# Will this change to a Trainium2 kernel pass its check?

The kernel runs 3 model parts in a row (gemma1b, dsv2, olmo1) on the 8 cores of one Trainium2 chip. It is written with Tile and Bass and kept as a source tree under src/, which a build step joins into one file. The check builds it, runs it in the instruction-level simulator with the race detector on, and compares the outputs with a reference. The source before the change passes.

## The change

~~~diff
--- a/src/common/setup.py
+++ b/src/common/setup.py
@@ -24,12 +24,12 @@
     t.where = nc.inline_tensor(tables.positions(), "positions32")
     return t
 def load_first(nc, ins, c, t):
-    nc.sync.dma_start(c.ident32[:], t.tables[:, 0:128])
     nc.scalar.preload_act_table_set(LOG_EXP)
+    nc.scalar.dma_start(t.grow0[:9, :], ins["gemma1b_g_a"].rearrange("(r d) -> r d", d=128))
+def load_gains(nc, ins, t):
     for name, (first, rows, _, _) in GAINS.items():
-        if first < LATER:
-            dst = t.grow[first - 9 : first - 9 + rows, :] if first else t.grow0[:9, :]
-            nc.scalar.dma_start(dst, ins[name].rearrange("(r d) -> r d", d=128))
+        if 0 < first < LATER:
+            nc.scalar.dma_start(t.grow[first - 9 : first - 9 + rows, :], ins[name].rearrange("(r d) -> r d", d=128))
 def load_own(nc, ins, c, t, pid):
     for i, name in enumerate(("cos", "sin")):
         mine = ins["gemma1b_" + name].rearrange("(j c) d -> c j d", c=8)[bass.ds(pid, 1), :, :]
--- a/src/common/stream.py
+++ b/src/common/stream.py
@@ -9,7 +9,8 @@
         self.ticks += 1
     def gate(self):
         self.need = self.ticks
-    def batch(self, *loads):
+    def batch(self, *loads, queue=None):
+        queue = queue or self.tc.nc.sync
         sem = self.sems[self.turn % self.DEPTH]
         tensors = list({id(load[0]): load[0] for load in loads}.values())
         with self.tc.tile_critical(name=f"load{self.turn}", done={(sem, 16 * len(loads)): [t[:] for t in tensors]}):
@@ -17,7 +18,7 @@
                 self.tc.nc.sync.wait_ge(self.pace, self.need)
                 self.need = 0
             for tensor, source, *dst in loads:
-                self.tc.nc.sync.dma_start(dst[0] if dst else tensor[:], source).then_inc(sem, 16)
+                queue.dma_start(dst[0] if dst else tensor[:], source).then_inc(sem, 16)
         self.turn += 1
     def run(self, batches):
         for loads in batches:
--- a/src/gemma1b/queries.py
+++ b/src/gemma1b/queries.py
@@ -9,9 +9,8 @@
         for part in range(2):
             for k in range(TILES):
                 last = nc.tensor.matmul(b[5 + part][:, :Q], m.wq[:, k, 128 * part : 128 * part + 128], m.hq[:, :, k, :], start=k == 0, stop=k == TILES - 1)
-                if part + k == 0:
-                    env.stream.tick()
             ready.append(s.pe.up(last))
+        env.stream.tick()
         lo, hi = b[5][:, :Q], b[6][:, :Q]
         view = lambda ap: ap.rearrange("p (c t) -> p c t", c=8)
         order = lambda ap: ap.rearrange("p (t c) -> p c t", c=8)
--- a/src/schedule.py
+++ b/src/schedule.py
@@ -49,11 +49,14 @@
         tail(env, g, d, o, outs)
 def gemma_attention(env, g, d, t):
     nc, tc, stream = env.nc, env.tc, env.stream
+    nc.sync.dma_start(env.c.ident32[:], t.tables[:, 0:128])
     setup.load_first(nc, env.ins, env.c, t)
+    *first, wo = g_layer.attention_loads(env, g)
+    for load in first:
+        stream.batch(*load, queue=nc.scalar)
+    setup.load_gains(nc, env.ins, t)
     pid = nc.sync.partition_id()
     g_entry.load(nc, env.ins, g, pid)
-    *first, wo = g_layer.attention_loads(env, g)
-    stream.run(first)
     setup.load_own(nc, env.ins, env.c, t, pid)
     with Round(tc, [g.hq[:], g.kvall[:], g.ysums[:], g.hall0[:], g.hall1[:]]) as r:
         g_entry.root(env, g)
~~~

## Review

The diff rewrites Stream.batch, moves the tick in queries.py and issues the first loads on nc.scalar while the pace wait stays on nc.sync. This look asks how src/common/stream.py defines sems, DEPTH, pace, tick, gate and run, since the diff's second hunk edits batch there.

~~~text
$ cat -n src/common/stream.py | sed -n '1,40p'
1	class Stream:
2	    DEPTH = 8
3	    def __init__(self, tc):
4	        self.tc, self.turn = tc, 0
5	        self.sems = [tc.alloc_semaphore(f"stream{i}") for i in range(self.DEPTH)]
6	        self.pace, self.ticks, self.need = tc.alloc_semaphore("pace"), 0, 0
7	    def tick(self):
8	        self.tc.nc.tensor.nop().then_inc(self.pace, 1)
9	        self.ticks += 1
10	    def gate(self):
11	        self.need = self.ticks
12	    def batch(self, *loads):
13	        sem = self.sems[self.turn % self.DEPTH]
14	        tensors = list({id(load[0]): load[0] for load in loads}.values())
15	        with self.tc.tile_critical(name=f"load{self.turn}", done={(sem, 16 * len(loads)): [t[:] for t in tensors]}):
16	            if self.need:
17	                self.tc.nc.sync.wait_ge(self.pace, self.need)
18	                self.need = 0
19	            for tensor, source, *dst in loads:
20	                self.tc.nc.sync.dma_start(dst[0] if dst else tensor[:], source).then_inc(sem, 16)
21	        self.turn += 1
22	    def run(self, batches):
23	        for loads in batches:
24	            self.batch(*loads)
25	def pieces(tensor, source, cuts, dst=None):
26	    dst = tensor[:] if dst is None else dst
27	    edges = [0, *cuts, source.shape[1]]
28	    return [(tensor, source[:, a:z, :], dst[:, a:z, :]) for a, z in zip(edges, edges[1:])]
~~~

Lines 1-24 answer it: DEPTH is 8, sems rotate by turn, tick is a nc.tensor nop incrementing pace, and gate makes the next batch wait on nc.sync. Who calls gate, tick and batch, and in what order, decides whether the moved tick or the new queue can block. This look asks what src/schedule.py, the diff's last hunk, shows of that order.

~~~text
$ cat -n src/schedule.py | sed -n '1,80p'
1	import src.dsv2.attn_out as d_attn_out
2	import src.dsv2.entry as d_entry
3	import src.dsv2.ffn as d_ffn
4	import src.dsv2.fold as d_fold
5	import src.dsv2.keys as d_keys
6	import src.dsv2.latent as d_latent
7	import src.dsv2.layer as d_layer
8	import src.dsv2.mix as d_mix
9	import src.dsv2.output as d_output
10	import src.dsv2.plan as d_plan
11	import src.dsv2.queries as d_queries
12	import src.dsv2.scores as d_scores
13	import src.gemma1b.attn_out as g_attn_out
14	import src.gemma1b.entry as g_entry
15	import src.gemma1b.ffn as g_ffn
16	import src.gemma1b.fold as g_fold
17	import src.gemma1b.keys as g_keys
18	import src.gemma1b.layer as g_layer
19	import src.gemma1b.mix as g_mix
20	import src.gemma1b.output as g_output
21	import src.gemma1b.plan as g_plan
22	import src.gemma1b.queries as g_queries
23	import src.gemma1b.scores as g_scores
24	import src.olmo1.cache as o_cache
25	import src.olmo1.entry as o_entry
26	import src.olmo1.layer as o_layer
27	import src.olmo1.mix as o_mix
28	import src.olmo1.output as o_output
29	import src.olmo1.plan as o_plan
30	import src.olmo1.scores as o_scores
31	import src.olmo1.token as o_token
32	from src.common import setup
33	from src.common.consts import GELU, LOG_EXP, SILU
34	from src.common.env import Env
35	from src.common.exchange import Round, on_rank0
36	def run(tc, ins, outs, stack):
37	    nc = tc.nc
38	    env = Env(tc, ins, stack)
39	    g = env.arena.lay("gemma", g_plan.TABLE)
40	    d = env.arena.lay("dsv2", d_plan.TABLE)
41	    o = env.arena.lay("olmo", o_plan.TABLE)
42	    t = setup.place(nc, env.arena)
43	    with tc.manual_schedule():
44	        gemma_attention(env, g, d, t)
45	        gemma_ffn(env, g, d)
46	        dsv2_attention(env, d, g, o)
47	        dsv2_out(env, d, g, o)
48	        dsv2_ffn(env, d, o)
49	        tail(env, g, d, o, outs)
50	def gemma_attention(env, g, d, t):
51	    nc, tc, stream = env.nc, env.tc, env.stream
52	    setup.load_first(nc, env.ins, env.c, t)
53	    pid = nc.sync.partition_id()
54	    g_entry.load(nc, env.ins, g, pid)
55	    *first, wo = g_layer.attention_loads(env, g)
56	    stream.run(first)
57	    setup.load_own(nc, env.ins, env.c, t, pid)
58	    with Round(tc, [g.hq[:], g.kvall[:], g.ysums[:], g.hall0[:], g.hall1[:]]) as r:
59	        g_entry.root(env, g)
60	        setup.fill_norm(nc, env.lanes, env.arena, env.c, t)
61	        g_entry.run(env, g)
62	        r.scatter(0, g.hmine[:])
63	        setup.fill_first(nc, env.lanes, env.arena, env.c, t)
64	        g_keys.run(env, g)
65	        r.gather(1, g.kvo[:])
66	        setup.load_rest(nc, env.ins, env.c, t)
67	        setup.mask(nc, env.lanes, env.c, t)
68	        g_queries.run(env, g)
69	        stream.gate()
70	        stream.batch(*wo)
71	        lifts = g_layer.lift_loads(env, g)
72	        stream.run([load] for load in lifts[:2])
73	        g_scores.run(env, g)
74	        g_mix.run(env, g)
75	        r.scatter(2, g.yhead[:])
76	        g_attn_out.run(env, g)
77	        stream.gate()
78	        more = d_layer.attention_loads(env, d)
79	        stream.batch(lifts[2])
80	        stream.batch(more["w_lift"], more["w_o"][0])
~~~

Lines 44-80 answer it: stream.gate() at line 69 follows g_queries.run at line 68, then wo and two lift loads go out. The setup loads named in the diff now issue around the weight batches. This look asks how src/common/setup.py places tables, grow0 and grow, and which functions read or overwrite them.

~~~text
$ cat -n src/common/setup.py | sed -n '1,80p'
1	import numpy as np
2	from concourse import bass, mybir
3	from src.common.arena import BF16, F32, WEIGHT, half
4	from src.common.consts import ALU, FAR, GAINS, LATER, LOG_EXP, ROWS
5	from src.common import tables
6	I32 = mybir.dt.int32
7	AT = WEIGHT + 138496
8	TEMPS = {
9	    "grow": (AT, [128, 128], BF16),
10	    "grow0": (AT + 11520, [128, 128], BF16),
11	    "key1": (AT + 256, [128, 8, 48], I32),
12	    "late": (AT + 8448, [128, 2, 384], F32),
13	    "own": (AT + 3328, [128, 2, 128], BF16),
14	    "query": (AT + 7424, [128, 2, 2, 128], BF16),
15	    "turns": (AT + 3840, [128, 256], F32),
16	    "grow2": (AT + 4864, [128, 128], BF16),
17	    "key2": (AT + 5120, [128, 8, 32], I32),
18	    "cs2": (AT + 6144, [128, 2, 2, 32], BF16),
19	    "cs2r": (AT + 6400, [128, 2, 2, 4, 32], BF16),
20	}
21	def place(nc, arena):
22	    t = arena.lay("setup", TEMPS)
23	    t.tables = nc.inline_tensor(np.concatenate([tables.identity(), tables.quarter_turn(32), tables.quarter_turn(64)], axis=1), "tables32")
24	    t.where = nc.inline_tensor(tables.positions(), "positions32")
25	    return t
26	def load_first(nc, ins, c, t):
27	    nc.sync.dma_start(c.ident32[:], t.tables[:, 0:128])
28	    nc.scalar.preload_act_table_set(LOG_EXP)
29	    for name, (first, rows, _, _) in GAINS.items():
30	        if first < LATER:
31	            dst = t.grow[first - 9 : first - 9 + rows, :] if first else t.grow0[:9, :]
32	            nc.scalar.dma_start(dst, ins[name].rearrange("(r d) -> r d", d=128))
33	def load_own(nc, ins, c, t, pid):
34	    for i, name in enumerate(("cos", "sin")):
35	        mine = ins["gemma1b_" + name].rearrange("(j c) d -> c j d", c=8)[bass.ds(pid, 1), :, :]
36	        nc.sync.dma_start(t.own[:48, i, :], mine.rearrange("o j d -> (o j) d"))
37	        tiles = ins["gemma1b_" + name].rearrange("(s k p) d -> s p k d", s=2, p=96)
38	        nc.sync.dma_start(t.query[:96, i, :, :], tiles[bass.ds(pid % 2, 1), :, :, :].rearrange("o p k d -> (o p) k d"))
39	    nc.sync.dma_start(c.pos[:, 2:6], t.where[:, bass.ds(pid * 4 + 2, 4)])
40	def load_rest(nc, ins, c, t):
41	    nc.gpsimd.iota(t.key1[:], [[1, 8], [8, 48]], base=0, channel_multiplier=0)
42	    nc.gpsimd.dma_start(t.turns[:], t.tables[:, 128:384])
43	    nc.gpsimd.dma_start(c.pos[:, 0:2], t.where[:, 0:2])
44	    for name, (first, rows, _, _) in GAINS.items():
45	        if first >= LATER:
46	            at = first - LATER
47	            nc.gpsimd.dma_start(t.grow2[at : at + rows, :], ins[name].rearrange("(r d) -> r d", d=128))
48	    for row, name in ((92, "olmo1_cos"), (93, "olmo1_sin")):
49	        for at in (0, 64):
50	            nc.gpsimd.dma_start(t.grow2[row - LATER : row - LATER + 1, at : at + 64], ins[name][:, :])
51	    for i, name in enumerate(("cos", "sin")):
52	        tiles = ins["dsv2_" + name].rearrange("(j q c) d -> c j q d", q=2, c=4)
53	        for k in range(4):
54	            nc.gpsimd.dma_start(t.cs2[32 * k : 32 * k + 32, i, :, :], tiles[k, :, :, :])
55	def gains(nc, dve, c, got, first, last):
56	    for at, count, added, factor in [*GAINS.values(), (92, 2, 0.0, 1.0)]:
57	        if first <= at < last:
58	            dve.up(nc.vector.tensor_scalar(c.gain[:, at : at + count], got[:, at - first : at - first + count], added, factor, ALU.add, ALU.mult))
59	def fill_norm(nc, lanes, arena, c, t):
60	    bank = arena.banks[1]
61	    with lanes.section("setup.norm", [c.ident, c.gain, t.grow0, bank]) as s:
62	        rows = s.pe.up(nc.tensor.transpose(half(bank)[:, 0:9], t.grow0[:9, :], c.ident[:9, :9]))
63	        nc.vector.wait_ge(s.pe.sem, rows)
64	        gains(nc, s.dve, c, half(bank), 0, 9)
65	def fill_first(nc, lanes, arena, c, t):
66	    b = arena.banks
67	    uses = [c.ident, c.gain, c.cos1, c.sin1, c.cosq, c.sinq, t.grow, t.own, t.query, b[0], b[2]]
68	    with lanes.section("setup", uses) as s:
69	        pe, act, dve = s.pe, s.act, s.dve
70	        count = LATER - 9
71	        rows = pe.up(nc.tensor.transpose(half(b[0])[:, 0:count], t.grow[:count, :], c.ident[:count, :count]))
72	        for i in range(2):
73	            last = nc.tensor.transpose(half(b[2])[:, 64 * i : 64 * i + 48], t.own[:48, i, :], c.ident[:48, :48])
74	            for k in range(2):
75	                at = 128 + 192 * i + 96 * k
76	                last = nc.tensor.transpose(half(b[2])[:, at : at + 96], t.query[:96, i, k, :], c.ident[:96, :96])
77	        own = pe.up(last)
78	        nc.scalar.wait_ge(pe.sem, own)
79	        nc.scalar.copy(c.cos1[:], half(b[2])[:, 0:48])
80	        nc.scalar.copy(c.sin1[:], half(b[2])[:, 64:112])
~~~

Lines 7-20 answer the placing of grow and grow0: TEMPS puts grow at AT, grow0 at AT + 11520 and own at AT + 3328, with AT equal to WEIGHT + 138496. Hazard one is gains or norms landing on bytes of a live weight. This look asks where the tiles of g_plan.TABLE, named at src/schedule.py line 39, lie against those offsets.

~~~text
$ cat -n src/gemma1b/plan.py | sed -n '1,60p'
1	from src.common.arena import BF16, F32, WEIGHT as W, WORK as A
2	TABLE = {
3	    "wk": (W, [128, 9, 256], BF16),
4	    "wv": (W + 4608, [128, 9, 256], BF16),
5	    "wq": (W + 9216, [128, 9, 256], BF16),
6	    "wo": (W + 13824, [128, 2, 1152], BF16),
7	    "gate": (W + 22080, [128, 9, 864], BF16),
8	    "up": (W + 37632, [128, 9, 864], BF16),
9	    "down": (W + 53184, [128, 7, 1152], BF16),
10	    "xo": (A, [128, 1152], BF16),
11	    "xt": (A + 2304, [128, 9, 48], F32),
12	    "sq": (A + 4032, [128, 9, 48], BF16),
13	    "xg": (A + 4896, [128, 9, 48], F32),
14	    "rs": (A + 49600, [128, 48], F32),
15	    "kprod": (A + 6624, [128, 4, 48], F32),
16	    "ksq": (A + 7392, [128, 2, 48], BF16),
17	    "krs": (A + 7584, [128, 48], F32),
18	    "kvo": (A + 7776, [128, 4, 48], BF16),
19	    "kvall": (A + 8160, [128, 8, 4, 48], BF16),
20	    "hmine": (A + 11232, [128, 8, 9, 24], BF16),
21	    "hq": (A + 39712, [128, 8, 9, 24], BF16),
22	    "vt": (A + 47008, [128, 2, 384], BF16),
23	    "v": (A + 43168, [128, 3, 256], BF16),
24	    "qprod": (A + 15168, [128, 4, 192], F32),
25	    "qsq": (A + 18240, [128, 2, 192], BF16),
26	    "qrs": (A + 19008, [128, 192], F32),
27	    "qt": (A + 19776, [128, 2, 192], BF16),
28	    "sm": (A + 20544, [128, 2, 384], F32),
29	    "p": (A + 23616, [128, 2, 384], BF16),
30	    "inv": (A + 25152, [128, 192], F32),
31	    "qraw": (A + 25920, [128, 2, 192], F32),
32	    "kraw": (A + 27456, [128, 2, 48], F32),
33	    "pt": (A + 28224, [128, 3, 192], BF16),
34	    "st": (A + 29376, [128, 16], F32),
35	    "mix": (A + 29440, [128, 2, 192], BF16),
36	    "yhead": (A + 15168, [128, 8, 9, 24], BF16),
37	    "ysums": (A + 49792, [128, 8, 9, 24], BF16),
38	    "t": (A + 30208, [128, 9, 48], F32),
39	    "h20": (A + 31936, [128, 5, 48], BF16),
40	    "h21": (A + 32416, [128, 4, 48], BF16),
41	    "x1": (A + 45280, [128, 9, 48], F32),
42	    "hall0": (A + 32800, [128, 8, 5, 48], BF16),
43	    "hall1": (A + 36640, [128, 8, 4, 48], BF16),
44	    "act": (A, [128, 3, 256], F32),
45	    "hida": (A + 3072, [128, 7, 256], BF16),
46	    "hidb": (A + 52096, [128, 7, 128], BF16),
47	    "parta": (A + 6912, [128, 8, 9, 32], BF16),
48	    "partb": (A, [128, 8, 9, 16], BF16),
49	    "sumsa": (A + 20544, [128, 8, 9, 32], BF16),
50	    "sumsb": (A + 49792, [128, 8, 9, 16], BF16),
51	    "fold": (A + 11520, [128, 9, 32], F32),
52	    "fsq": (A + 12672, [128, 9, 32], BF16),
53	    "nat": (A + 26304, [128, 1152], BF16),
54	}
~~~

src/schedule.py lines 55, 71 and 72 take the loads from g_layer. Hazard two is the count and length of the batches on nc.scalar and the reuse of the tiles by wo and the lifts after the moved tick. This look asks which tensors attention_loads and lift_loads in src/gemma1b/layer.py fill.

~~~text
$ cat -n src/gemma1b/layer.py | sed -n '1,50p'
1	from src.common.stream import pieces
2	from src.gemma1b.config import HIDDEN_TILES
3	def rows(env, name):
4	    return env.ins["gemma1b_" + name].rearrange("(k p) n -> p k n", p=128)
5	def attention_loads(env, m):
6	    return [[(w, rows(env, name))] for w, name in ((m.wk, "w_k"), (m.wv, "w_v"), (m.wq, "w_q"), (m.wo, "w_o"))]
7	def lift_loads(env, m):
8	    return [(m.gate, rows(env, "w_gate")), *pieces(m.up, rows(env, "w_up"), (6,))]
9	def lower_loads(env, m):
10	    down = env.ins["gemma1b_w_down"]
11	    full = len(HIDDEN_TILES) - 1
12	    tail = HIDDEN_TILES[-1][1]
13	    body = down[: 128 * full, :].rearrange("(k p) n -> p k n", p=128)
14	    return [[(m.down, body, m.down[:, :full, :]), (m.down, down[128 * full :, :], m.down[:tail, full, :])]]
~~~

layer.py lines 5-8 give one tile per batch, wk, wv, wq and wo. plan.py lines 3-9 put these four and gate, up and down at separate offsets up to W + 69312 (53184 plus 7 * 1152 * 2), under AT at 138496; hazard one closes for gemma's own weights. Hazard two: does src/gemma1b/queries.py, which the diff edits, tick before anything that the gated wo load could feed?

~~~text
$ cat -n src/gemma1b/queries.py | sed -n '1,45p'
1	from src.common.consts import gain
2	from src.common import heads
3	from src.gemma1b.config import QUERIES as Q, TILES
4	def run(env, m):
5	    nc, lanes, c, b = env.nc, env.lanes, env.c, env.banks
6	    uses = [m.hq, m.wq, m.qprod, m.qraw, m.qsq, m.qrs, m.qt, c.ones, c.gain, c.eps, c.cosq, c.sinq, b[5], b[6], b[7]]
7	    with lanes.section("gemma.queries", uses) as s:
8	        ready = []
9	        for part in range(2):
10	            for k in range(TILES):
11	                last = nc.tensor.matmul(b[5 + part][:, :Q], m.wq[:, k, 128 * part : 128 * part + 128], m.hq[:, :, k, :], start=k == 0, stop=k == TILES - 1)
12	                if part + k == 0:
13	                    env.stream.tick()
14	            ready.append(s.pe.up(last))
15	        lo, hi = b[5][:, :Q], b[6][:, :Q]
16	        view = lambda ap: ap.rearrange("p (c t) -> p c t", c=8)
17	        order = lambda ap: ap.rearrange("p (t c) -> p c t", c=8)
18	        counts, raws = heads.leave(nc, s, m.qsq, m.qraw, lo, hi, gain(c, "gemma1b_g_qn"), ready)
19	        half = lambda i: view(m.qraw[:, i, :])
20	        turned = heads.turn(nc, s, half(0), half(1), order(c.cosq[:]), order(c.sinq[:]), lambda i: view(m.qprod[:, i, :]), raws)
21	        total = heads.totals(nc, s, c.ones, b[7][:, :Q], m.qsq, counts)
22	        heads.finish(nc, s, m.qt, lambda i: m.qprod[:, i, :], m.qrs[:], b[7][:, :Q], total, turned, c.eps[:, 1:2])
~~~

Lines 9-14 answer it: part + k is 0 once, so one tick per section before and after; the new nop follows the last wq matmul, inside the section and with no read of wo between. Hazard three: batches now start on nc.scalar, yet sems serve again at turn 8. Where does lib/concourse implement tile_critical's done argument, used in stream.py line 15?

~~~text
$ grep -rnE 'def tile_critical|done\b.*=|def manual_schedule|class .*Critical|def tile_.*sem|dma_queue|hwdge|num_dma_sem' lib/concourse
(library or docs, not printed)
~~~

That grep pointed to lib/concourse/tile_rust.pyi lines 667-673 and 849-854 for manual_schedule and tile_critical. Hazard three is still open: turn 8 comes back to the semaphore of turn 0, which nc.scalar now fills. What does the stub say about how a done semaphore counts, which engine may increment it, and what holds a reader?

~~~text
$ cat -n lib/concourse/tile_rust.pyi | sed -n '845,915p'
(library or docs, not printed)
~~~

Stub lines 849-855 show only the signature: done maps a semaphore and a count to access patterns, and sync_engine is optional. How done counts is not shown. Hazard three still turns on that, so this look asks what docs says of done= and of a semaphore filled again from another engine's queue.

~~~text
$ grep -rnE 'done=|`done`|second section|two queues|different queues|same queue|other queue|another queue' docs
(library or docs, not printed)
~~~

The grep pointed to docs/trainium-docs/programming-models/02-tile.md lines 135-160: counts in done= are taken from a section's entry, and sections may share a semaphore. Hazard three, src/common/stream.py line 13, needs more: does Tile order a shared semaphore's later section itself, and does any rule there break when the tick lies inside the queries section?

~~~text
$ cat -n docs/trainium-docs/programming-models/02-tile.md | sed -n '116,165p'
(library or docs, not printed)
~~~

Tile doc lines 147-157 answer it for sections with done=: listed values count from the section's entry, a body instruction is held back by earlier work on any tensor it touches, and this core's increments of a listed semaphore wait for the count of the section before; these lines name no exception for another queue, so sem reuse at turn 8 looks ordered. Nothing in lines 116-164 forbids the tick. Hazard four: is GAINS' entry at 0 the gemma1b_g_a of nine rows, and who else uses tick, grow0, ident32 and load_first?

~~~text
$ grep -rnE 'LATER =|_g_[a-z]+": \(|GAINS =|ident32|grow0|load_first|load_gains|\.tick\(|stream\.gate|ticks|\.pace|WEIGHT =|WORK =|def section|DONE|sync\.wait_ge|scalar\.dma_start' src
src/olmo1/scores.py:8:    with env.lanes.section("olmo.products", [*keys, m.qr, m.s, c.ident32, b[0], b[1]]) as s:
src/olmo1/scores.py:16:        s.pe.up(nc.tensor.transpose(b[1][:PAIRS, :128], m.s[:, :], c.ident32[:, :]))
src/olmo1/scores.py:34:    with env.lanes.section("olmo.flip", [m.p, m.pt, m.new, c.ident, c.ident32, c.ones, b[2], b[4]]) as s:
src/olmo1/scores.py:38:        nc.tensor.matmul(b[4][:, :PAIRS], m.new[:PAIRS, :], c.ident32[:PAIRS, :PAIRS], start=True, stop=True)
src/gemma1b/queries.py:13:                    env.stream.tick()
src/gemma1b/attn_out.py:14:                    env.stream.tick()
src/gemma1b/entry.py:10:    with lanes.section("gemma.root", [m.xo, m.xt, m.sq, m.rs, c.ident, c.ident32, c.ones, c.eps, b[6], b[7]]) as s:
src/gemma1b/entry.py:15:        ident = dve.up(nc.vector.tensor_copy(c.ident[:], c.ident32[:]))
src/schedule.py:52:    setup.load_first(nc, env.ins, env.c, t)
src/schedule.py:69:        stream.gate()
src/schedule.py:77:        stream.gate()
src/schedule.py:87:    stream.gate()
src/schedule.py:105:        stream.gate()
src/schedule.py:116:        stream.gate()
src/schedule.py:129:        env.stream.gate()
src/schedule.py:140:    env.stream.gate()
src/schedule.py:156:        stream.gate()
src/common/stream.py:6:        self.pace, self.ticks, self.need = tc.alloc_semaphore("pace"), 0, 0
src/common/stream.py:8:        self.tc.nc.tensor.nop().then_inc(self.pace, 1)
src/common/stream.py:9:        self.ticks += 1
src/common/stream.py:11:        self.need = self.ticks
src/common/stream.py:17:                self.tc.nc.sync.wait_ge(self.pace, self.need)
src/common/order.py:34:    def section(self, name, uses):
src/common/setup.py:10:    "grow0": (AT + 11520, [128, 128], BF16),
src/common/setup.py:26:def load_first(nc, ins, c, t):
src/common/setup.py:27:    nc.sync.dma_start(c.ident32[:], t.tables[:, 0:128])
src/common/setup.py:31:            dst = t.grow[first - 9 : first - 9 + rows, :] if first else t.grow0[:9, :]
src/common/setup.py:32:            nc.scalar.dma_start(dst, ins[name].rearrange("(r d) -> r d", d=128))
src/common/setup.py:61:    with lanes.section("setup.norm", [c.ident, c.gain, t.grow0, bank]) as s:
src/common/setup.py:62:        rows = s.pe.up(nc.tensor.transpose(half(bank)[:, 0:9], t.grow0[:9, :], c.ident[:9, :9]))
src/common/consts.py:7:GAINS = {
src/common/consts.py:8:    "gemma1b_g_a": (0, 9, 1.0, D1), "gemma1b_g_a2": (9, 9, 1.0, D1), "gemma1b_g_m": (18, 9, 1.0, D1), "gemma1b_g_m2": (27, 9, 1.0, D1),
src/common/consts.py:9:    "gemma1b_g_kn": (36, 2, 0.0, 16.0), "gemma1b_g_qn": (38, 2, 0.0, 1.0),
src/common/consts.py:10:    "dsv2_g_a": (40, 16, 0.0, D2), "dsv2_g_m": (56, 16, 0.0, D2), "dsv2_g_c": (72, 4, 0.0, math.sqrt(512.0)), "olmo1_g_a": (76, 16, 0.0, D2),
src/common/consts.py:12:LATER = 40
src/common/consts.py:17:    "ident32": (CONST + 512, [128, 128], F32),
src/dsv2/queries.py:17:                    env.stream.tick()
~~~

The grep answers the first part: consts.py line 8 gives gemma1b_g_a (0, 9), lines 8-9 and 12 leave five entries from 9 to 38 for load_gains, and ident32 stays a plain sync load read at entry.py line 15. Hazard five is the order on the two queues: which engine does g_entry.load use, and does its section wait on anything the change moved?

~~~text
$ cat -n src/gemma1b/entry.py | sed -n '1,60p'
1	from concourse import bass
2	from src.common import norms
3	from src.common.arena import half
4	from src.common.consts import ALU, EPS, gain
5	from src.gemma1b.config import OWN, TILES, TURN
6	def load(nc, ins, m, pid):
7	    nc.sync.dma_start(m.xo[:OWN, :], ins["gemma1b_x"].rearrange("(j c) d -> c j d", c=8)[bass.ds(pid, 1), :, :].rearrange("o j d -> (o j) d"))
8	def root(env, m):
9	    nc, lanes, c, b = env.nc, env.lanes, env.c, env.banks
10	    with lanes.section("gemma.root", [m.xo, m.xt, m.sq, m.rs, c.ident, c.ident32, c.ones, c.eps, b[6], b[7]]) as s:
11	        pe, act, dve = s.pe, s.act, s.dve
12	        nc.vector.memset(c.ones[:], 1.0)
13	        for i, value in enumerate(EPS):
14	            nc.vector.memset(c.eps[:, i : i + 1], value)
15	        ident = dve.up(nc.vector.tensor_copy(c.ident[:], c.ident32[:]))
16	        nc.tensor.wait_ge(dve.sem, ident)
17	        for k in range(TILES):
18	            last = nc.tensor.transpose(half(b[6])[:, 48 * k : 48 * k + 48], m.xo[:OWN, 128 * k : 128 * k + 128], c.ident[:OWN, :OWN])
19	        own = pe.up(last)
20	        flat = lambda t: t[:].rearrange("p n t -> p (n t)")
21	        nc.scalar.wait_ge(pe.sem, own)
22	        sq = act.up(norms.squares(nc, flat(m.sq), half(b[6])[:, 0:432]))
23	        nc.vector.wait_ge(act.sem, sq)
24	        dve.up(nc.vector.tensor_copy(flat(m.xt), half(b[6])[:, 0:432]))
25	        nc.tensor.wait_ge(act.sem, sq)
26	        total = pe.up(norms.total(nc, c.ones, b[7][:, :OWN], lambda k: m.sq[:, k, :], TILES))
27	        norms.root(nc, s, m.rs[:], b[7][:, :OWN], c.eps[:, 0:1], (pe, total))
28	def run(env, m):
29	    nc, lanes, c = env.nc, env.lanes, env.c
30	    with lanes.section("gemma.entry", [m.xt, m.xg, m.rs, m.hmine, c.gain]) as s:
31	        dve = s.dve
32	        xg = dve.up(nc.vector.tensor_tensor(m.xg[:], m.xt[:], norms.over_tokens(gain(c, "gemma1b_g_a"), OWN), ALU.mult))
33	        nc.vector.wait_ge(dve.sem, xg)
34	        halves = lambda ap: ap.rearrange("p n (s t) -> p s n t", s=2)
35	        for i in range(2):
36	            got = dve.up(nc.vector.tensor_tensor(m.hmine[:, i, :, :], halves(m.xg[:])[:, i, :, :], norms.over_tiles(m.rs[:, TURN * i : TURN * i + TURN], TILES), ALU.mult))
37	        nc.vector.wait_ge(dve.sem, got)
38	        nc.scalar.wait_ge(dve.sem, got)
39	        pair = lambda ap: ap.rearrange("p s n t -> p (s n t)")
40	        copies = pair(m.hmine[:, 0:2, :, :]).unsqueeze(1).to_broadcast([128, 2, 432])
41	        dve.up(nc.vector.tensor_copy(m.hmine[:, 2:6, :, :].rearrange("p (r s) n t -> p r (s n t)", r=2), copies))
42	        s.act.up(nc.scalar.copy(pair(m.hmine[:, 6:8, :, :]), pair(m.hmine[:, 0:2, :, :])))
~~~

entry.py line 7 answers it: g_entry.load is a sync load, and lines 10-27 have nc.scalar wait only for semaphore counts of earlier program steps. No line read shows a wait on anything issued later. src/common/order.py was not read. Does the check on the changed kernel bear it out?

## Verdict

1. The change moves the wk, wv and wq batches from nc.sync to nc.scalar, before the x load; splits off load_gains behind them; and moves the queries tick after its last wq matmul.
2. Memory: plan.py 3-9 ends gemma's weights at W + 69312; setup.py 7-20 starts the setup tiles at W + 138496. No shared bytes among these. consts.py 8-12 and the diff show grow0 and five grow loads still issued, before fill_norm and fill_first read them (setup.py 59-71).
3. Lost waits: for a section with done=, 02-tile.md 153 has Tile hold a body instruction back behind earlier work on any tensor it touches, and hold later code that relies on what the body does with a listed tile until that tile's value is reached. Closed.
4. Counts: turn 8 reuses the semaphore of wk, now from another queue. For sections with done=, listed values count from the entry (line 147), and this core's increments of a listed semaphore wait for the count of the section before (line 157). Closed.
5. Pace: queries.py 9-14 ticks once per section before and after, so need stays 1 at schedule.py 69. The wait stays on nc.sync and need is 0 for the first three batches. Closed.
6. Deadlock, the weightiest risk: the gated wo load (schedule.py 70) waits for a nop behind eighteen matmuls. They read wq and hq and follow in program order only earlier steps; wo is not read. The nc.scalar waits in entry.py also point back. Bank 6 is likely freed by earlier steps; order.py was unread, so a small part stays open.
7. The nop now stands behind all eighteen matmuls instead of the first. The kernel likely passes.

Forecast: passes.

## The check

~~~text
tile_stack_gemma1b_dsv2_olmo1.py: 49 modules, 1630 lines
Relative error of output 0 in the simulator: 5.003e-03
Relative error of output 1 in the simulator: 6.582e-03
Relative error of output 2 in the simulator: 7.500e-03
1 passed
~~~

## What the pass rests on

The check bears the review out: three relative errors from 5.003e-03 to 7.500e-03 and a pass. The gated wo load rests on one order: its wait is met by the tick in gemma queries, ahead of any wo read. From the grep line for src/gemma1b/attn_out.py 14: does the next tick stand behind a matmul that reads wo?

~~~text
$ cat -n src/gemma1b/attn_out.py | sed -n '1,30p'
1	from src.common.consts import ALU, GELU, gain
2	from src.common import norms
3	from src.gemma1b.config import HEADS, OWN, SPLIT, TILES, TURN
4	def run(env, m):
5	    nc, lanes, c, b = env.nc, env.lanes, env.c, env.banks
6	    uses = [m.ysums, c.ident, m.sq, m.xg, m.rs, m.t, m.xt, m.x1, m.h20, m.h21, c.ones, c.gain, c.eps, b[6], b[7], b[5]]
7	    with lanes.section("gemma.attn_out", uses) as s:
8	        pe, act, dve = s.pe, s.act, s.dve
9	        for i in range(2):
10	            for h in range(HEADS):
11	                at = TURN * TILES * i
12	                last = nc.tensor.matmul(b[6][:, at : at + TURN * TILES], c.ident[:, :], m.ysums[:, 2 * h + i, :, :], start=h == 0, stop=h == HEADS - 1)
13	                if i + h == 0:
14	                    env.stream.tick()
15	        full = pe.up(last)
16	        y = b[6][:, : OWN * TILES].rearrange("p (s n t) -> p n s t", s=2, n=TILES)
17	        halves = lambda ap: ap.rearrange("p n (s t) -> p n s t", s=2)
18	        nc.scalar.wait_ge(pe.sem, full)
19	        sq = act.up(norms.squares(nc, halves(m.sq[:]), y))
20	        nc.tensor.wait_ge(act.sem, sq)
21	        total = pe.up(norms.total(nc, c.ones, b[7][:, :OWN], lambda k: m.sq[:, k, :], TILES))
22	        nc.vector.wait_ge(act.sem, sq)
23	        gains = gain(c, "gemma1b_g_a2").unsqueeze(2).unsqueeze(3).to_broadcast([128, TILES, 2, TURN])
24	        yg = dve.up(nc.vector.tensor_tensor(halves(m.xg[:]), y, gains, ALU.mult))
25	        root = norms.root(nc, s, m.rs[:], b[7][:, :OWN], c.eps[:, 0:1], (pe, total))
26	        nc.vector.wait_ge(act.sem, root)
27	        nc.vector.wait_ge(dve.sem, yg)
28	        t = dve.up(nc.vector.tensor_tensor(m.t[:], m.xg[:], norms.over_tiles(m.rs[:], TILES), ALU.mult))
29	        nc.vector.wait_ge(dve.sem, t)
30	        x1 = dve.up(nc.vector.tensor_tensor(m.x1[:], m.xt[:], m.t[:], ALU.add))
~~~

The next tick's place among the steps between schedule.py lines 70 and 76 matters as much. From the diff's tick and gate names in stream.py: which lines of src call tick, set need or touch pace, so that a second increment before the wo read can be found or excluded?

~~~text
$ grep -rnE 'tick\(|\.need|pace|\.ticks|m\.wo\b|g\.wo\b' src
src/gemma1b/mix.py:6:    with env.lanes.section("gemma.mix", [m.v, m.pt, m.inv, m.mix, m.wo, m.yhead, env.c.ones, *b]) as s:
src/gemma1b/mix.py:19:            lambda n, k: m.wo[:, k, 128 * n : 128 * n + 128],
src/gemma1b/queries.py:13:        env.stream.tick()
src/gemma1b/layer.py:6:    return [[(w, rows(env, name))] for w, name in ((m.wk, "w_k"), (m.wv, "w_v"), (m.wq, "w_q"), (m.wo, "w_o"))]
src/gemma1b/attn_out.py:14:                    env.stream.tick()
src/common/arena.py:1:from types import SimpleNamespace
src/common/arena.py:20:        return SimpleNamespace(**out)
src/common/stream.py:6:        self.pace, self.ticks, self.need = tc.alloc_semaphore("pace"), 0, 0
src/common/stream.py:7:    def tick(self):
src/common/stream.py:8:        self.tc.nc.tensor.nop().then_inc(self.pace, 1)
src/common/stream.py:9:        self.ticks += 1
src/common/stream.py:11:        self.need = self.ticks
src/common/stream.py:17:            if self.need:
src/common/stream.py:18:                self.tc.nc.sync.wait_ge(self.pace, self.need)
src/common/stream.py:19:                self.need = 0
src/common/ffn.py:17:                    tick()
src/common/ffn.py:57:            tick()
src/dsv2/mix.py:6:    with env.lanes.section("dsv2.mix", [m.v, m.pt, m.inv, m.mix, m.wo, m.part, c.ones, *b[:7]]) as s:
src/dsv2/mix.py:23:            lambda n, k: m.wo[:, k, 128 * n : 128 * n + 128],
src/dsv2/queries.py:17:                    env.stream.tick()
src/dsv2/layer.py:6:    loads["w_o"] = pieces(m.wo, rows(env, "w_o"), (1,))
~~~

The section helper at src/common/order.py line 34, shown by the earlier grep, was left unread in the review. How does a section open its tile_critical, and which counts does it list in done?

~~~text
$ cat -n src/common/order.py | sed -n '1,60p'
1	ENGINES = ("pe", "act", "dve", "pool")
2	class Line:
3	    def __init__(self, sem):
4	        self.sem, self.n = sem, 0
5	    def up(self, ins):
6	        ins.then_inc(self.sem, 1)
7	        self.n += 1
8	        return self.n
9	class Section:
10	    def __init__(self, tc, name, sems, uses):
11	        self.tc, self.name, self.uses, self.done = tc, name, list(uses), {}
12	        self.lines = {e: Line(sems[e]) for e in ENGINES}
13	        self.early = set()
14	    def __enter__(self):
15	        self.pe, self.act, self.dve, self.pool = (self.lines[e] for e in ENGINES)
16	        self.ctx = self.tc.tile_critical(name=self.name, done=self.done)
17	        self.ctx.__enter__()
18	        return self
19	    def free(self, line, count, *tensors):
20	        self.done.setdefault((line.sem, count), []).extend(t[:] for t in tensors)
21	        self.early |= {id(t) for t in tensors}
22	    def __exit__(self, *exc):
23	        if exc[0] is None:
24	            last = [t[:] for t in self.uses if id(t) not in self.early]
25	            for line in self.lines.values():
26	                if line.n:
27	                    self.done.setdefault((line.sem, line.n), []).extend(last)
28	        return self.ctx.__exit__(*exc)
29	class Lanes:
30	    RING = 4
31	    def __init__(self, tc):
32	        self.tc, self.turn = tc, 0
33	        self.sets = [{e: tc.alloc_semaphore(f"lane_{e}{i}") for e in ENGINES} for i in range(self.RING)]
34	    def section(self, name, uses):
35	        sems = self.sets[self.turn % self.RING]
36	        self.turn += 1
37	        return Section(self.tc, name, sems, uses)
~~~

attn_out.py line 14 ticks behind a matmul on ysums, and mix.py lists wo at line 6 and reads it at line 19; the grep of tick calls showed none in gemma's scores or mix. order.py lines 14-27 open tile_critical with done counts of the lanes, not of pace; a build-time view stays unshown. Does the kernel stop when the wo load waits for the later tick?

The change keeps one order: the tick that meets the wo load's pace wait (schedule.py gate after g_queries.run) stands on nc.tensor ahead of the gemma mix section, which reads wo (mix.py line 19). With need one higher, the load waits on nc.sync for the tick of attn_out.py line 14. That tick follows mix, which waits on nc.tensor for wo, so load and reader wait on each other. The kernel should fail as a deadlock, likely in the run, with nc.sync on pace and nc.tensor on stream3.

~~~diff
--- a/src/schedule.py
+++ b/src/schedule.py
@@ -69,7 +69,7 @@
         setup.load_rest(nc, env.ins, env.c, t)
         setup.mask(nc, env.lanes, env.c, t)
         g_queries.run(env, g)
-        stream.gate()
+        stream.need = stream.ticks + 1
         stream.batch(*wo)
         lifts = g_layer.lift_loads(env, g)
         stream.run([load] for load in lifts[:2])
~~~

Deadlock, likely in the run rather than at the build: nc.sync waits for pace at 2, while nc.tensor waits for stream3, which the wo load at turn 3 fills. No output should be compared.

~~~text
tile_stack_gemma1b_dsv2_olmo1.py: 49 modules, 1630 lines
E   concourse.bass_interp.DeadlockException: Deadlock detected!
Core 3 deadlocked waiting for Sem125 (pace), sem=1 is_ge 2 in I-536
Core 3 deadlocked waiting for Sem101 (lane_pe0), sem=9 is_ge 18 in I-7949
Core 3 deadlocked waiting for Sem101 (lane_pe0), sem=9 is_ge 10 in I-615
Core 3 deadlocked waiting for Sem120 (stream3), sem=0 is_ge 16 in I-611
Core 3 deadlocked waiting for Sem101 (lane_pe0), sem=9 is_ge 11 in I-619
(cores stuck: [0, 1, 2, 3, 4, 5, 6, 7]; every core's waits and its program are in check.log)
1 failed
~~~

## Why

In the changed src/gemma1b/queries.py the tick, an nc.tensor nop that increments pace, follows the wq matmuls but still comes ahead of g_mix.run, which reads wo. The gate in src/schedule.py after g_queries.run asks for pace 1, so the wo load's wait on nc.sync needs no increment from behind that reader. The changed kernel passed. With only that load's need raised by one, the tick of attn_out.py, behind g_mix.run, had to meet it, and all eight cores deadlocked: core 3 showed pace at 1 against 2 and stream3, the wo load's semaphore, at 0 against 16. The runs do not isolate the move to nc.scalar or the later gains. To carry away: in these runs the wo load held when a tick ahead of wo's reader met its pace count, and deadlocked when it needed a tick behind that reader.

Read before the verdict: src/common/stream.py:1-40, src/schedule.py:1-80, src/common/setup.py:1-80, src/gemma1b/plan.py:1-60, src/gemma1b/layer.py:1-50, src/gemma1b/queries.py:1-45, lib/concourse/tile_rust.pyi:845-915, docs/trainium-docs/programming-models/02-tile.md:116-165, src/gemma1b/entry.py:1-60.
